# Will this change to a Trainium2 kernel pass its check?

The kernel runs 3 model parts in a row (tinystar, lstm, stablelm) on the 8 cores of one Trainium2 chip. It is written with Tile and Bass and kept as a source tree under src/, which a build step joins into one file. The check builds it, runs it in the instruction-level simulator with the race detector on, and compares the outputs with a reference. The source before the change passes.

## The change

~~~diff
--- a/src/common/stream.py
+++ b/src/common/stream.py
@@ -1,5 +1,6 @@
 RING = 10
 RUN, LONG = 512, 1536
+PAUSE = 600
 def split(out, in_, n):
     return [(out[:, i:i + n], in_[:, i:i + n]) for i in range(0, out.shape[1], n)]
 class Load:
@@ -33,6 +34,9 @@
         self.loads, self.sent = [], 0
     def add(self, loads):
         self.loads += loads
+    def behind(self, s, lane, n):
+        s.sp.wait(lane, n)
+        self.lanes.nc.sync.nop(cycle_cnt=PAUSE)
     def pump(self, s, n=1):
         for load in self.loads[self.sent:self.sent + n]:
             lane = self.rings[self.sent % RING]
--- a/src/duet.py
+++ b/src/duet.py
@@ -90,22 +90,22 @@
         low, high, y0, y1 = (0, 1), (2, 3), list(self.outputs.y0.values()), self.outputs.y1
         return (
             (self.second_drive, self.pump(3), self.drive(1, low), self.warm(2), self.turn(6)),
-            (self.drive(1, high), self.own_inputs, self.pump(2), self.drive(2, low), self.own_rows(0), self.first_rows(0), self.warm(4, 7), self.decode.prepare,
+            (self.drive(1, high), self.own_inputs, self.pump(3), self.drive(2, low), self.own_rows(0), self.first_rows(0), self.warm(4, 7), self.decode.prepare,
              self.turn(6)),
             (self.pump(2), self.drive(2, high), self.drive(3, low + high), self.fold(2)),
-            (self.pump(2), self.turned, self.qkv(0), self.qkv(1), self.own_rows(2), self.stored(*y0[:2])),
-            (self.own_columns, self.pump(4), self.rotate, self.own_rows(3), self.queries, self.scores(0), self.rows(0), self.scores(1)),
-            (self.pump(3), self.scores(2), self.qkv(2), self.rows(1), self.weigh(0), self.scores(3), self.weigh(1), self.rows(2), self.spread(0),
-             self.stored(*y0[2:4])),
-            (self.pump(1), self.mixed(0), self.rows(3), self.spread(1), self.weigh(2), self.mixed(1), self.weigh(3), self.spread(2), self.own_rows(4)),
-            (self.taken(0), self.finished(0), self.mixed(2), self.spread(3), self.own_rows(5), self.mixed(3), self.stored(*y0[4:], *y1[:2])),
+            (self.pump(3), self.turned, self.qkv(0), self.qkv(1), self.stored(*y0[:2])),
+            (self.own_columns, self.pump(3), self.rotate, self.qkv(2), self.queries, self.scores(0), self.rows(0)),
+            (self.pump(3), self.scores(1), self.own_rows(2), self.weigh(0), self.scores(2), self.rows(1), self.spread(0), self.weigh(1), self.stored(*y0[2:4])),
+            (self.pump(2), self.scores(3), self.rows(2), self.mixed(0), self.rows(3), self.weigh(2), self.spread(1), self.own_rows(3)),
+            (self.mixed(1), self.taken(0), self.finished(0), self.weigh(3), self.spread(2), self.mixed(2), self.spread(3), self.mixed(3), self.own_rows(4, 5),
+             self.stored(*y0[4:], y1[0])),
         )
     def sends(self):
         ls, sl, out = self.ls, self.sl, self.outputs
         first = lambda n, *rows: [lambda: self.exchange.to_first(*(out.rows(ls, i) for i in rows), kept=[out.tokens(ls, n)])]
         store = lambda *ns: [lambda: out.store_tokens(*ns)]
-        behind = (first(0), first(1), [], first(2) + store(0, 1), first(3, 0), first(4) + store(2, 3), first(5, 1),
-                  store(4, 5) + [lambda i=i: out.store_rows(i) for i in range(2)])
+        behind = (first(0), first(1), [], first(2) + store(0, 1), first(3, 0), first(4) + store(2, 3), first(5),
+                  store(4, 5) + [lambda: out.store_rows(0)])
         return [([lambda: self.exchange.gather(sl.x[:], ls.first[:])] if n == 2 else [], b) for n, b in enumerate(behind)]
     def run(self, outputs):
         self.outputs = outputs
@@ -115,7 +115,7 @@
             start.start_state(s, arena, c, ls)
             c.table(s, Act.Exp)
         for n, (pieces, sends) in enumerate(zip(self.pieces(), self.sends())):
-            steps.run(lanes, arena, c, ls, n, self.exchange, pieces, sends, ahead.get(n, {}))
+            steps.run(lanes, arena, c, ls, n, self.stream, self.exchange, pieces, sends, ahead.get(n, {}))
             if n == 2:
                 with Section(lanes, "statistics") as s:
                     heads.statistics(s, sl)
@@ -130,11 +130,11 @@
             self.exchange.gather(sl.mixall[half][:].rearrange("p r u b -> p r (u b)"), sl.mixt[half][:].rearrange("p u b -> p (u b)"))
         output.run(lanes, arena, sl, 0)
         output.run(lanes, arena, sl, 1)
-        rows = [outputs.rows(ls, i) for i in (2, 3)]
+        rows = [outputs.rows(ls, i) for i in (1, 2, 3)]
         last = [(sl.y2all[half][part], sl.y2[half][part], lambda r, half=half, part=part: sl.y2all[half][part, r, :], range(8))
                 for half, part in enumerate((slice(0, 64), slice(64, 128)))]
-        self.exchange.to_first(rows[0], last[0], rows[1], last[1], settle=ls.y0[:])
-        for i in (2, 3):
+        self.exchange.to_first(*rows[:2], last[0], rows[2], last[1], settle=ls.y0[:])
+        for i in (1, 2, 3):
             outputs.store_rows(i)
         for half in range(2):
             outputs.store_last(sl.y2all[half], half)
--- a/src/lstm/steps.py
+++ b/src/lstm/steps.py
@@ -1,6 +1,6 @@
 from src.common.order import Section
 from src.lstm import cell
-def run(lanes, arena, c, p, n, exchange, pieces, sends, ahead):
+def run(lanes, arena, c, p, n, stream, exchange, pieces, sends, ahead):
     i, t = divmod(n, 2)
     with Section(lanes, f"step{n}") as s:
         s.early(s.pe, arena.pairs[cell.PAIR[i]])
@@ -21,8 +21,7 @@
         s.give(p.w_back.name, s.pe)
         s.done(s.pe, p.w_back, state, arena.pairs[cell.PAIR[i]])
         s.stated = s.dve.n
-        s.sp.wait(s.dve, s.stated)
-        lanes.nc.sync.nop(cycle_cnt=600)
+        stream.behind(s, s.dve, s.stated)
         for piece in pieces:
             piece(s)
     for send in sends[0]:
--- a/src/schedule.py
+++ b/src/schedule.py
@@ -24,15 +24,15 @@
     slots = ts.slots.tensors
     for i, load in enumerate(values[12:]):
         load.over(sl.keys[i])
-    for i, slot in ((0, 5), (2, 2), (4, 3), (6, 4)):
+    for i, slot in ((0, 1), (2, 2), (4, 3), (6, 4)):
         for load in values[i:i + 2]:
             load.over(slots[slot])
     w_back, w_in, h0a, h0b, c0, b_in, b_out, w_own = lstm_load.loads(ins, c, ls)
-    for slot, loads in ((0, w_q), (1, w_k), (6, (c0, *w_v))):
+    for slot, loads in ((0, w_q), (5, w_k), (6, (c0, *w_v))):
         for load in loads:
             load.over(slots[slot])
-    return [*first, *second[:3], w_back, w_in, h0a, h0b, b_in, b_out, w_own, *second[3:], c0, *values[:2], *keys[:12], *w_q, *keys[12:15], *w_v, *w_k,
-            keys[15], *values[2:12], *w_o, *values[12:]]
+    return [*first, *second[:3], w_back, w_in, h0a, h0b, b_in, b_out, w_own, *second[3:], c0, *w_k, *keys[:12], *w_q, *keys[12:15], *w_v,
+            keys[15], *values[:12], w_o[0], *values[12:], w_o[1]]
 def run(tc, ins, outs):
     nc = tc.nc
     arena, lanes = Arena(nc), Lanes(tc, DMAS)
--- a/src/stablelm/plan.py
+++ b/src/stablelm/plan.py
@@ -2,7 +2,7 @@
 from src.common.norm import STATS
 from src.stablelm.config import BATCH, CHUNK, GROUPS, HALF, HEADS, KT, OWN, PER, ROT, RUN
 KB = 1024
-VALUES = (("ring", 45 * KB), ("ring", 18 * KB), ("ring", 27 * KB), ("ring", 36 * KB), ("raw", 0), ("ring", 0), ("keys", 0), ("keys", 8 * KB))
+VALUES = (("ring", 9 * KB), ("ring", 18 * KB), ("ring", 27 * KB), ("ring", 36 * KB), ("raw", 0), ("ring", 0), ("keys", 0), ("keys", 8 * KB))
 class Plan:
     def __init__(self, arena):
         const = arena.region("const", skip=14 * KB + 512)
@@ -16,8 +16,8 @@
         self.stack = const.take("sl_stack", [P, OWN // HEADS], BF16)
         self.place = const.take("sl_place", [P, PER], F32)
         self.quarter = const.take("sl_quarter", [P, GROUPS], F32)
-        self.w = [arena.region("ring", skip=skip * KB).take(f"sl_w{n}", [P, KT, OWN], BF16) for n, skip in (("q", 0), ("k", 9), ("v", 54))]
-        self.w_o = arena.region("ring", skip=9 * KB).take("sl_w_o", [P, KT, OWN], BF16)
+        self.w = [arena.region("ring", skip=skip * KB).take(f"sl_w{n}", [P, KT, OWN], BF16) for n, skip in (("q", 0), ("k", 45), ("v", 54))]
+        self.w_o = arena.region("ring", skip=45 * KB).take("sl_w_o", [P, KT, OWN], BF16)
         keys = arena.region("keys")
         self.keys = [keys.take(f"sl_k{i}", [P, CHUNK, P, 2], BF16) for i in range(BATCH // CHUNK)]
         keys = arena.region("keys", skip=P)
@@ -30,7 +30,10 @@
         self.mv = early.take("sl_mv", [P, 2], F32)
         self.rstd = early.take("sl_rstd", [P, 1], F32)
         self.stat = early.take("sl_stat", [P, 8, GROUPS], F32)
-        self.ht = arena.region("act", skip=26112).take("sl_ht", [P, KT // 2, P], BF16)
+        early = arena.region("act", skip=26112)
+        self.ht = early.take("sl_ht", [P, KT // 2, P], BF16)
+        self.m1 = early.take("sl_m1", [P, HEADS, P], BF16)
+        self.mix32 = early.take("sl_mix32", [P, OWN], F32)
         early = arena.region("act", skip=26112 + 4 * KB)
         self.qkv = early.take("sl_qkv", [P, 3 * OWN], F32)
         self.rot = early.take("sl_rot", [P, 2, 8 * 2 * ROT], F32)
@@ -48,8 +51,6 @@
         self.conv = dead.take("sl_conv", [P, 2, P], F32)
         assert dead.at <= arena.region("const", skip=11 * KB).at
         late = arena.region("act", skip=16 * KB)
-        self.m1 = late.take("sl_m1", [P, HEADS, P], BF16)
-        self.mix32 = late.take("sl_mix32", [P, OWN], F32)
         self.mixb = late.take("sl_mixb", [P, OWN], BF16)
         self.mixt = [late.take(f"sl_mixt{i}", [P, 2, P // 2], BF16) for i in range(2)]
         self.y2 = [late.take(f"sl_y2{i}", [P, OWN], BF16) for i in range(2)]
--- a/src/tinystar/layers.py
+++ b/src/tinystar/layers.py
@@ -1,16 +1,16 @@
 from src.tinystar import attend, ffn, project, start
 from src.tinystar.config import LAYERS
 def run(lanes, arena, c, p, stream, exchange, ins, vectors, y, beside):
-    gap = start.run(lanes, arena, c, p, stream, ins, *vectors, beside.vectors)
+    gap = start.run(lanes, arena, c, p, stream, ins, *vectors)
     for l in range(LAYERS):
         project.run(lanes, arena, c, p, l, stream, ((5, 0), (2, 3))[l])
         exchange.gather(p.kvall[l][:], p.kv[:])
         if l == 0:
-            start.later(lanes, arena, c, p, gap)
+            start.later(lanes, arena, c, p, gap, beside.vectors)
         attend.run(lanes, arena, c, p, l, stream, (10, 12)[l])
         if l == 0:
             start.second_vectors(lanes, arena, c, p, beside.columns)
             ffn.run(lanes, arena, c, p, l, stream, exchange, (1, 1, 0), lambda s: attend.clear(s, p))
         else:
-            ffn.run(lanes, arena, c, p, l, stream, exchange, (2, 5, 2), beside.hidden, y, beside.wait, beside.hand_over)
+            ffn.run(lanes, arena, c, p, l, stream, exchange, (2, 5, 0), beside.hidden, y, beside.wait, beside.hand_over)
 
--- a/src/tinystar/project.py
+++ b/src/tinystar/project.py
@@ -68,7 +68,7 @@
         tiles = normed(s, arena, c, p, l, G_A, B_A, x, columns)
         s.done(s.dve, p.mv, p.xn, x)
         keys_values(s, arena, p, l, tiles)
-        s.sp.wait(s.dve, s.dve.n)
+        stream.behind(s, s.dve, s.dve.n)
         stream.pump(s, loads[0])
         s.done(s.pe, p.xn, c.ident)
         w = p.slots.take()
--- a/src/tinystar/start.py
+++ b/src/tinystar/start.py
@@ -26,7 +26,7 @@
     s.done(s.dve, gap, p.mask, c.core)
     s.done(s.act, p.maskt, arena.pairs[3])
     s.done(s.pe, arena.pairs[3])
-def run(lanes, arena, c, p, stream, ins, vectors, others, more):
+def run(lanes, arena, c, p, stream, ins, vectors, others):
     nc = lanes.nc
     gap = arena.region("act", skip=36 * 1024).take("gap", [P, 2 * P], F32)
     gaps(nc, gap)
@@ -46,11 +46,11 @@
         load.other_vectors(s, ins, p, 0, others)
         load.first_vectors(s, ins, p, 1, others)
         load.other_vectors(s, ins, p, 1, others)
-        more(s)
     return gap
-def later(lanes, arena, c, p, gap):
+def later(lanes, arena, c, p, gap, more):
     with Section(lanes, "masks") as s:
         masks(s, arena, c, p, gap)
+        more(s)
         s.done(s.pe, p.mask, c.ident)
 def second_vectors(lanes, arena, c, p, more):
     with Section(lanes, "vectors") as s:
~~~

## Review

The change moves sl_m1 and sl_mix32 from the region at act plus 16 KB to the one at 26112, and moves slots of the ring. In src/stablelm/plan.py, the file of those hunks: which tiles share the act and ring bytes with them, and at which offsets?

~~~text
$ cat -n src/stablelm/plan.py | sed -n '1,65p'
1	from src.common.types import BF16, F32, P
2	from src.common.norm import STATS
3	from src.stablelm.config import BATCH, CHUNK, GROUPS, HALF, HEADS, KT, OWN, PER, ROT, RUN
4	KB = 1024
5	VALUES = (("ring", 45 * KB), ("ring", 18 * KB), ("ring", 27 * KB), ("ring", 36 * KB), ("raw", 0), ("ring", 0), ("keys", 0), ("keys", 8 * KB))
6	class Plan:
7	    def __init__(self, arena):
8	        const = arena.region("const", skip=14 * KB + 512)
9	        self.rows = const.take("sl_rows", [2 * KT, P], BF16)
10	        self.gain = const.take("sl_gain", [P, KT], F32)
11	        self.shift = const.take("sl_shift", [P, KT], BF16)
12	        self.shifted = const.take("sl_shifted", [P, 6], F32)
13	        self.bias = const.take("sl_bias", [P, 3 * OWN], BF16)
14	        self.cs16 = const.take("sl_cs16", [P, 4, ROT], BF16)
15	        self.cs = const.take("sl_cs", [P, 4, ROT], F32)
16	        self.stack = const.take("sl_stack", [P, OWN // HEADS], BF16)
17	        self.place = const.take("sl_place", [P, PER], F32)
18	        self.quarter = const.take("sl_quarter", [P, GROUPS], F32)
19	        self.w = [arena.region("ring", skip=skip * KB).take(f"sl_w{n}", [P, KT, OWN], BF16) for n, skip in (("q", 0), ("k", 9), ("v", 54))]
20	        self.w_o = arena.region("ring", skip=9 * KB).take("sl_w_o", [P, KT, OWN], BF16)
21	        keys = arena.region("keys")
22	        self.keys = [keys.take(f"sl_k{i}", [P, CHUNK, P, 2], BF16) for i in range(BATCH // CHUNK)]
23	        keys = arena.region("keys", skip=P)
24	        self.raw = [keys.take(f"sl_raw{i}", [P, CHUNK, RUN], BF16) for i in range(BATCH // CHUNK)]
25	        places = [(name, skip + at) for name, skip in VALUES for at in (0, 4 * KB)]
26	        self.values = [arena.region(name, skip=skip).take(f"sl_v{i}", [P, CHUNK, RUN], BF16) for i, (name, skip) in enumerate(places)]
27	        early = arena.region("act")
28	        self.x = early.take("sl_x", [P, 8, P // 2 + STATS], F32)
29	        self.xown = early.take("sl_xown", [P, OWN], BF16)
30	        self.mv = early.take("sl_mv", [P, 2], F32)
31	        self.rstd = early.take("sl_rstd", [P, 1], F32)
32	        self.stat = early.take("sl_stat", [P, 8, GROUPS], F32)
33	        self.ht = arena.region("act", skip=26112).take("sl_ht", [P, KT // 2, P], BF16)
34	        early = arena.region("act", skip=26112 + 4 * KB)
35	        self.qkv = early.take("sl_qkv", [P, 3 * OWN], F32)
36	        self.rot = early.take("sl_rot", [P, 2, 8 * 2 * ROT], F32)
37	        self.qd = early.take("sl_qd", [P, OWN], BF16)
38	        self.qx = early.take("sl_qx", [P, 2, HEADS, BATCH], BF16)
39	        assert early.at <= arena.region("act", skip=36 * KB).at
40	        late = arena.region("act", skip=8 * KB)
41	        self.y2all = [late.take(f"sl_y2all{i}", [P, 8, OWN], BF16) for i in range(2)]
42	        self.xn = arena.region("act", skip=43904).take("sl_xn", [P, HALF], BF16)
43	        dead = arena.region("const", skip=2 * KB)
44	        self.scores = dead.take("sl_scores", [P, GROUPS, P], F32)
45	        self.back = dead.take("sl_back", [P, GROUPS, P], BF16)
46	        self.weights = dead.take("sl_weights", [P, GROUPS, P], BF16)
47	        self.px = [dead.take(f"sl_px{g}", [P, 2, 8, PER], BF16) for g in range(GROUPS)]
48	        self.conv = dead.take("sl_conv", [P, 2, P], F32)
49	        assert dead.at <= arena.region("const", skip=11 * KB).at
50	        late = arena.region("act", skip=16 * KB)
51	        self.m1 = late.take("sl_m1", [P, HEADS, P], BF16)
52	        self.mix32 = late.take("sl_mix32", [P, OWN], F32)
53	        self.mixb = late.take("sl_mixb", [P, OWN], BF16)
54	        self.mixt = [late.take(f"sl_mixt{i}", [P, 2, P // 2], BF16) for i in range(2)]
55	        self.y2 = [late.take(f"sl_y2{i}", [P, OWN], BF16) for i in range(2)]
56	        late = arena.region("act", skip=3 * KB)
57	        self.mixall = [late.take(f"sl_mixall{i}", [P, 8, 2, P // 2], BF16) for i in range(2)]
~~~

The lines show sl_m1 first at 16 KB before the change and sl_qkv at 26112 plus 4 KB; the hunks put sl_m1 after sl_ht at 26112 and leave sl_mixb first at 16 KB. Sizes need HEADS and OWN. From the hunks of src/duet.py: where do spread, mixed and queries go?

~~~text
$ cat -n src/duet.py | sed -n '1,80p'
1	from src.common import norm
2	from src.common.order import Section
3	from src.common.types import Act
4	from src.common.warm import warm
5	from src.lstm import cell, project, start, steps
6	from src.lstm.config import FORGET, IN
7	from src.stablelm import attend, heads, load, output
8	class Early:
9	    def __init__(self, lanes, arena, c, ls, sl, keys, ins, vectors):
10	        self.arena, self.c, self.ls, self.sl, self.keys, self.ins, self.lane = arena, c, ls, sl, keys, ins, vectors
11	    def vectors(self, s):
12	        load.small(s, self.ins, self.sl, self.lane)
13	    def columns(self, s):
14	        load.columns(s, self.arena, self.c, self.sl, 4)
15	    def hidden(self, s):
16	        self.keys.turn(s, 20)
17	    def wait(self, s):
18	        heads.shift(s, self.arena, self.c, self.sl, 0, 4)
19	        heads.fold(s, self.sl, 0)
20	    def hand_over(self, s, ready):
21	        start.turned(s, self.arena, self.c, self.ls, ready)
22	class Duet:
23	    def __init__(self, lanes, arena, c, ls, sl, keys, stream, exchange):
24	        self.lanes, self.arena, self.c, self.ls, self.sl, self.stream, self.exchange = lanes, arena, c, ls, sl, stream, exchange
25	        self.keys, self.decode, self.own = keys, attend.Decode(lanes.nc, arena, c, sl), lanes.dma()
26	    def turn(self, n):
27	        return lambda s: self.keys.turn(s, n)
28	    def pump(self, n, behind=False):
29	        def piece(s):
30	            if behind:
31	                s.sp.wait(s.dve, s.dve.n)
32	            self.stream.pump(s, n)
33	        return piece
34	    def drive(self, i, quarters, step=(0, 1)):
35	        return lambda s: cell.drive(s, self.arena, self.ls, i, quarters, step)
36	    def second_drive(self, s):
37	        self.drive(0, range(4), (1,))(s)
38	    def shift(self, s):
39	        for n in (1, 2):
40	            heads.shift(s, self.arena, self.c, self.sl, n, 3 + n)
41	    def fold(self, n):
42	        return lambda s: heads.fold(s, self.sl, n)
43	    def warm(self, n, bank=5):
44	        def piece(s):
45	            warm(s, self.arena, bank, self.c.ident[:], self.ls.w_back[:, 0, :], n)
46	            s.done(s.pe, self.c.ident)
47	        return piece
48	    def stored(self, *tensors):
49	        return lambda s: s.hold(s.dve, s.stated, *tensors)
50	    def own_inputs(self, s):
51	        project.own_columns(s, self.c, self.ls, s.dve)
52	    def own_rows(self, *steps):
53	        def piece(s):
54	            for n in steps:
55	                project.rows(s, self.arena, self.c, self.ls, n, 7, s.act)
56	        return piece
57	    def first_rows(self, n):
58	        return lambda s: project.first_rows(s, self.arena, self.ls, n, 6)
59	    def own_columns(self, s):
60	        load.own_input(s, self.c, self.sl, self.own)
61	    def qkv(self, part):
62	        return lambda s: heads.project(s, self.arena, self.c, self.sl, part)
63	    def rotate(self, s):
64	        heads.rotate(s, self.sl)
65	    def queries(self, s):
66	        heads.spread(s, self.arena, self.c, self.sl, self.decode)
67	    def scores(self, g):
68	        return lambda s: self.decode.scores(s, g)
69	    def rows(self, *groups):
70	        return lambda s: self.decode.rows(s, *groups)
71	    def weigh(self, g):
72	        return lambda s: self.decode.weigh(s, g)
73	    def spread(self, g):
74	        return lambda s: self.decode.spread(s, g)
75	    def mixed(self, g):
76	        return lambda s: self.decode.mix(s, g)
77	    def taken(self, half):
78	        def piece(s):
79	            self.decode.take(s, 2 * half)
80	            self.decode.take(s, 2 * half + 1)
~~~

The lines of src/stablelm/plan.py left the element sizes open. From self.qkv and self.m1 there: which code reads and writes sl_m1 and sl_mix32 and reads sl_qkv, and in which pieces of the stablelm attention?

~~~text
$ cat -n src/stablelm/attend.py | sed -n '70,149p'
70	        s.dve.wait_self()
71	        s.dve.mark(nc.vector.reciprocal(col(4), col(4)))
72	        s.dve.wait_self()
73	        s.dve.mark(nc.vector.tensor_scalar(p.weights[:, g, :], p.weights[:, g, :], col(4), None, Alu.mult))
74	        s.dve.mark(nc.vector.tensor_tensor(col(5), col(2), col(4), Alu.mult))
75	        s.dve.wait_self()
76	        s.dve.mark(nc.vector.transpose(p.back[:, g, :], p.weights[:, g, :]))
77	        s.dve.wait_self()
78	        src = p.back[:, g, :].rearrange("p (r s b) -> p r s b", r=2, s=2)
79	        out = p.px[g][:].rearrange("p r (h s) b -> p h r s b", s=2)
80	        s.act.wait(s.dve, s.dve.n)
81	        for h in range(HEADS):
82	            rows = slice(h * PER, (h + 1) * PER)
83	            moves.copy(s, s.dve if h < 2 else s.act, out[rows, h], src[rows])
84	        for lane in (s.act, s.dve):
85	            self.note(s, lane, "spread", g)
86	            s.done(lane, p.stat, p.weights, p.back, p.px[g])
87	    def mix(self, s, g):
88	        nc, p, bank = self.nc, self.p, MIX[g]
89	        s.claim(s.pe, bank)
90	        self.follow(s, s.pe, "spread", g)
91	        ps = self.arena.bank(bank)[:, 0:8 * PER]
92	        for b in range(g * PER, (g + 1) * PER):
93	            values, at = p.values[b // CHUNK], b % PER * 8
94	            s.arrived(s.pe, values)
95	            for pair in range(2):
96	                last = nc.tensor.matmul(ps[:, at:at + 8], lhsT=values[:, b % CHUNK, pair * P:(pair + 1) * P], rhs=p.px[g][:, pair, :, b % PER],
97	                                        start=at == 0 and pair == 0, stop=b % PER == PER - 1 and pair == 1, skip_group_check=True)
98	        s.pe.mark(last)
99	        self.note(s, s.pe, "mixed", g)
100	        s.done(s.pe, p.px[g], self.arena.pairs[bank // 2], *p.values[PARTS * g:PARTS * (g + 1)])
101	    def take(self, s, g):
102	        p, pair = self.p, self.arena.pairs[MIX[g] // 2]
103	        src = self.arena.bank(MIX[g])[:, 0:8 * PER].rearrange("p (b h s) -> p s h b", h=HEADS, s=2)
104	        for t, lane in enumerate((s.act, s.dve)):
105	            rows = slice(t * E, (t + 1) * E)
106	            self.follow(s, lane, "mixed", g)
107	            moves.copy(s, lane, p.m1[rows, :, g * PER:(g + 1) * PER], src[rows, t])
108	            self.note(s, lane, "taken", g)
109	            s.give(MIX[g], lane)
110	            s.done(lane, p.m1, pair)
111	    def new_weights(self, s, half):
112	        rows = slice(half * 64, half * 64 + 64)
113	        for g in (2 * half, 2 * half + 1):
114	            self.follow(s, s.dve, "spread", g)
115	        s.dve.wait_self()
116	        s.claim(s.pe, 6)
117	        s.give(6, s.dve, regroup(s, self.p, self.arena.bank(6), self.p.stat[:, 5, :], self.p.stat[:, 6, :], half, rows))
118	    def finish(self, s, half):
119	        nc, p = self.nc, self.p
120	        rows = slice(half * 64, half * 64 + 64)
121	        for g in (2 * half, 2 * half + 1):
122	            self.follow(s, s.pe, "taken", g)
123	        s.claim(s.pe, 2 + half)
124	        ps = self.arena.bank(2 + half)[rows, 0:OWN]
125	        for h in range(HEADS):
126	            last = nc.tensor.matmul(ps[:, h * E:(h + 1) * E], lhsT=p.m1[:, h, rows], rhs=p.stack[:], start=h == 0, stop=h == 3, skip_group_check=True)
127	        n = s.pe.mark(last)
128	        s.done(s.pe, self.arena.pairs[1])
129	        heads = lambda t: t.rearrange("p (h e) -> p h e", e=E)
130	        new = heads(p.qkv[rows, 2 * OWN:])
131	        s.claim(s.dve, "qkv")
132	        s.dve.wait_self()
133	        s.dve.mark(nc.vector.tensor_tensor(heads(p.mix32[rows, :]), new, p.stat[rows, 6, :].unsqueeze(2).to_broadcast([64, HEADS, E]), Alu.mult))
134	        s.dve.wait_self()
135	        s.dve.wait(s.pe, n)
136	        n = s.dve.mark(nc.vector.tensor_tensor(p.mixb[rows, :], p.mix32[rows, :], ps, Alu.add))
137	        s.done(s.dve, self.arena.pairs[1])
138	        s.claim(s.pe, 7)
139	        s.pe.wait(s.dve, n)
140	        out = self.arena.bank16(7)[:, 0:P]
141	        n = moves.turn(s, self.c, out, [p.mixb[rows, u * P:(u + 1) * P] for u in range(2)], rows)
142	        s.give(7, s.dve, moves.copy_after(s, s.dve, p.mixt[half][:].rearrange("p u b -> p (u b)"), out, (s.pe, n)))
143	        s.done(s.pe, p.m1, p.stack, p.mixb, self.c.ident, self.arena.pairs[3])
144	        s.alone(self.c, s.dve, p.mixt[half])
145	        s.done(s.dve, p.mix32, p.mixb, p.stat, p.qkv, self.arena.pairs[3])
~~~

The lines show m1 written by ACT and DVE in take, read by PE in finish, and mix32 written beside reads of qkv; all share one region. Which regions and slots lie in act and ring?

~~~text
$ grep -rnE '^[A-Z0-9, ]+ = |region\(|def (region|take|pairs|bank)|slots = |Slots\(' src
src/main.py:2:EIGHT = ("core_a", "core_b", "hbm")
src/duet.py:77:    def taken(self, half):
src/outputs.py:4:TOKENS = ((0, 1), (2, 3), (4,), (5,), (6,), (7,))
src/tinystar/config.py:1:LAYERS = 2
src/tinystar/config.py:2:TOKENS, D, HEADS, E, FFN = 1024, 768, 12, 64, 3072
src/tinystar/config.py:3:KT = D // 128
src/tinystar/config.py:4:UT = FFN // 2 // 128
src/tinystar/config.py:5:BLOCKS = UT // KT
src/tinystar/config.py:6:EPS = 1e-5
src/tinystar/config.py:7:SCALE = 0.125
src/tinystar/config.py:8:NEG = -1e30
src/tinystar/config.py:9:JT = 8
src/tinystar/config.py:10:PARTS = (slice(0, 512), slice(512, D))
src/tinystar/config.py:11:GROUPS, PER = 3, 4
src/tinystar/config.py:12:ROWS = 32
src/tinystar/config.py:14:VECTORS = 49
src/tinystar/start.py:31:    gap = arena.region("act", skip=36 * 1024).take("gap", [P, 2 * P], F32)
src/tinystar/plan.py:6:        act = arena.region("act")
src/tinystar/plan.py:11:        act = arena.region("act", skip=12 * 1024)
src/tinystar/plan.py:35:        self.tokens = arena.region("act", skip=37 * 1024).take("ts_tokens", [P, D], BF16)
src/tinystar/plan.py:36:        const = arena.region("const", skip=2048)
src/tinystar/plan.py:38:        late = arena.region("act", skip=43904)
src/tinystar/plan.py:46:        ring = arena.region("ring")
src/tinystar/plan.py:47:        self.slots = Slots([ring.take(f"ts_w{i}", [P, 6, D], BF16) for i in range(7)])
src/tinystar/ffn.py:15:def bank(arena, h):
src/tinystar/attend.py:6:FIRST = {3: 0, 2: 6, 1: 2, 0: 2}
src/tinystar/attend.py:7:LATER = {3: 0, 1: 2, 2: 0, 0: 2}
src/tinystar/attend.py:8:UNITS = ((6, 7), (4, 5), (3,), (2,), (1,), (0,))
src/schedule.py:17:SENDS = 2 + 2 * 2 + 2 + STEPS + 6 + 1 + STEPS // 2 + 2 + 2 + 1
src/schedule.py:18:DMAS = RING + 5
src/schedule.py:24:    slots = ts.slots.tensors
src/common/norm.py:4:STATS = 6
src/common/arena.py:2:KB = 1024
src/common/arena.py:3:SIZES = {F32: 4, BF16: 2, U8: 1}
src/common/arena.py:4:REGIONS = {
src/common/arena.py:11:END = 160 * KB + 47616 + 128
src/common/arena.py:15:    def take(self, name, shape, dtype):
src/common/arena.py:31:    def region(self, name, skip=0):
src/common/arena.py:34:    def bank(self, i, n=1):
src/common/arena.py:37:    def bank16(self, i, n=1):
(103 lines in all)
~~~

The sequence of run in src/duet.py was cut at line 80. From self.pieces there: in which order do the remaining lines run finished, sends and the stores?

~~~text
$ cat -n src/duet.py | sed -n '80,145p'
80	            self.decode.take(s, 2 * half + 1)
81	            self.decode.new_weights(s, half)
82	        return piece
83	    def finished(self, half):
84	        return lambda s: self.decode.finish(s, half)
85	    def ahead(self):
86	        return {0: {FORGET: (self.shift, self.fold(1))}, 2: {FORGET: (self.own_rows(1),), IN: (self.first_rows(1),)}}
87	    def turned(self, s):
88	        heads.turned(s, self.arena, self.c, self.sl)
89	    def pieces(self):
90	        low, high, y0, y1 = (0, 1), (2, 3), list(self.outputs.y0.values()), self.outputs.y1
91	        return (
92	            (self.second_drive, self.pump(3), self.drive(1, low), self.warm(2), self.turn(6)),
93	            (self.drive(1, high), self.own_inputs, self.pump(2), self.drive(2, low), self.own_rows(0), self.first_rows(0), self.warm(4, 7), self.decode.prepare,
94	             self.turn(6)),
95	            (self.pump(2), self.drive(2, high), self.drive(3, low + high), self.fold(2)),
96	            (self.pump(2), self.turned, self.qkv(0), self.qkv(1), self.own_rows(2), self.stored(*y0[:2])),
97	            (self.own_columns, self.pump(4), self.rotate, self.own_rows(3), self.queries, self.scores(0), self.rows(0), self.scores(1)),
98	            (self.pump(3), self.scores(2), self.qkv(2), self.rows(1), self.weigh(0), self.scores(3), self.weigh(1), self.rows(2), self.spread(0),
99	             self.stored(*y0[2:4])),
100	            (self.pump(1), self.mixed(0), self.rows(3), self.spread(1), self.weigh(2), self.mixed(1), self.weigh(3), self.spread(2), self.own_rows(4)),
101	            (self.taken(0), self.finished(0), self.mixed(2), self.spread(3), self.own_rows(5), self.mixed(3), self.stored(*y0[4:], *y1[:2])),
102	        )
103	    def sends(self):
104	        ls, sl, out = self.ls, self.sl, self.outputs
105	        first = lambda n, *rows: [lambda: self.exchange.to_first(*(out.rows(ls, i) for i in rows), kept=[out.tokens(ls, n)])]
106	        store = lambda *ns: [lambda: out.store_tokens(*ns)]
107	        behind = (first(0), first(1), [], first(2) + store(0, 1), first(3, 0), first(4) + store(2, 3), first(5, 1),
108	                  store(4, 5) + [lambda i=i: out.store_rows(i) for i in range(2)])
109	        return [([lambda: self.exchange.gather(sl.x[:], ls.first[:])] if n == 2 else [], b) for n, b in enumerate(behind)]
110	    def run(self, outputs):
111	        self.outputs = outputs
112	        lanes, arena, c, ls, sl, ahead = self.lanes, self.arena, self.c, self.ls, self.sl, self.ahead()
113	        start.send_inputs(ls, self.exchange)
114	        with Section(lanes, "start_state") as s:
115	            start.start_state(s, arena, c, ls)
116	            c.table(s, Act.Exp)
117	        for n, (pieces, sends) in enumerate(zip(self.pieces(), self.sends())):
118	            steps.run(lanes, arena, c, ls, n, self.exchange, pieces, sends, ahead.get(n, {}))
119	            if n == 2:
120	                with Section(lanes, "statistics") as s:
121	                    heads.statistics(s, sl)
122	                norm.power(lanes, c, sl, self.exchange.cc.last_trigger)
123	                with Section(lanes, "centre") as s:
124	                    heads.centre(s, sl)
125	        with Section(lanes, "mix") as s:
126	            self.taken(1)(s)
127	            self.finished(1)(s)
128	            self.own_rows(6, 7)(s)
129	        for half in range(2):
130	            self.exchange.gather(sl.mixall[half][:].rearrange("p r u b -> p r (u b)"), sl.mixt[half][:].rearrange("p u b -> p (u b)"))
131	        output.run(lanes, arena, sl, 0)
132	        output.run(lanes, arena, sl, 1)
133	        rows = [outputs.rows(ls, i) for i in (2, 3)]
134	        last = [(sl.y2all[half][part], sl.y2[half][part], lambda r, half=half, part=part: sl.y2all[half][part, r, :], range(8))
135	                for half, part in enumerate((slice(0, 64), slice(64, 128)))]
136	        self.exchange.to_first(rows[0], last[0], rows[1], last[1], settle=ls.y0[:])
137	        for i in (2, 3):
138	            outputs.store_rows(i)
139	        for half in range(2):
140	            outputs.store_last(sl.y2all[half], half)
~~~

The printed lines left KT, OWN and the act neighbours open and, with the hunk, showed own_rows(2) to own_rows(4) in later steps and own_rows(5) later within step 7. From ls.y0 and project.rows in src/duet.py: where does src/lstm/plan.py place its tiles in act and ring, and what do they share?

~~~text
$ cat -n src/lstm/plan.py | sed -n '1,50p'
1	from src.common.types import BF16, F32, P
2	from src.common.norm import STATS
3	from src.lstm.config import AHEAD, FT, HID, KT, PER, SEQS, STEPS
4	class Plan:
5	    def inputs(self, n, k):
6	        src = self.xt[0] if n == 0 else self.xt[1]
7	        return src[:].rearrange("p r (n f b) -> p n f r b", f=FT, b=PER)[:, max(n - 1, 0), k]
8	    def __init__(self, arena):
9	        early = arena.region("act", skip=3072)
10	        self.xt = [early.take(f"ls_xt{i}", [P, 8, n * FT * PER], BF16) for i, n in enumerate(AHEAD)]
11	        act = arena.region("act", skip=12 * 1024)
12	        self.state = [act.take(f"ls_state{i}", [P, KT, SEQS], BF16) for i in range(STEPS)]
13	        h0t = act.at
14	        self.h0t = act.take("ls_h0t", [P, KT, SEQS], BF16)
15	        self.xown = arena.place("ls_xown", [P, STEPS, SEQS], BF16, h0t)
16	        act = arena.region("act", skip=36 * 1024)
17	        self.send = [act.take(f"ls_send{i}", [P, SEQS], BF16) for i in range(2)]
18	        self.cell = [act.take(f"ls_cell{i}", [P, SEQS], F32) for i in range(2)]
19	        self.gate = act.take("ls_gate", [P, 4, SEQS], F32)
20	        self.prod = act.take("ls_prod", [P, 2, SEQS], F32)
21	        self.xsend = act.take("ls_xsend", [P, STEPS, FT, PER], BF16)
22	        self.y1 = [act.take(f"ls_y1{i}", [SEQS, 2, P], BF16) for i in range(4)]
23	        self.y0 = arena.region("act", skip=46080).take("y0", [P, FT * P], BF16)
24	        const = arena.region("const", skip=11 * 1024)
25	        self.w_own = const.take("ls_w_own", [P, KT, P], BF16)
26	        self.b_out = const.take("ls_b_out", [P, P], BF16)
27	        self.b_in = const.take("ls_b_in", [4, P], BF16)
28	        self.b_gate = const.take("ls_b_gate", [P, 4], F32)
29	        self.natural = const.take("ls_natural", [SEQS, SEQS], BF16)
30	        raw = arena.region("raw")
31	        self.w_in = raw.take("ls_w_in", [P, KT, 4 * P], BF16)
32	        self.w_back = raw.take("ls_w_back", [P, KT, 4 * P], BF16)
33	        keys = arena.region("keys", skip=60 * 1024 + P)
34	        self.h0 = [keys.take(f"ls_h0{i}", [SEQS, HID // 2], BF16) for i in range(2)]
35	        late = arena.region("ring", skip=62 * 1024)
36	        self.c0 = late.take("ls_c0", [SEQS, P], BF16)
37	        self.first = late.take("ls_first", [P, P // 2 + STATS], F32)
~~~

From self.ht, self.m1 and self.mix32 in src/stablelm/plan.py: what do KT, OWN, BATCH, HEADS, HALF, CHUNK and PER equal?

~~~text
$ grep -rnE '^(from|[A-Z][A-Z0-9_, ]*) ?=|p\.(ht|qkv|rot|qd|qx)\b|sl\.(ht|qkv|xn)\b|def ' src/stablelm
src/stablelm/config.py:1:BATCH, D, HEADS, E, PAST = 128, 2048, 4, 64, 128
src/stablelm/config.py:2:HALF = D // 2
src/stablelm/config.py:3:KT = D // 128
src/stablelm/config.py:4:OWN = HEADS * E
src/stablelm/config.py:5:RUN = 4 * E
src/stablelm/config.py:6:GROUPS, PER = 4, 32
src/stablelm/config.py:7:CHUNK = 8
src/stablelm/config.py:8:PARTS = PER // CHUNK
src/stablelm/config.py:9:ROT = 8
src/stablelm/config.py:10:EPS = 1e-6
src/stablelm/config.py:11:SCALE = 0.125
src/stablelm/output.py:4:def run(lanes, arena, p, half):
src/stablelm/plan.py:4:KB = 1024
src/stablelm/plan.py:5:VALUES = (("ring", 45 * KB), ("ring", 18 * KB), ("ring", 27 * KB), ("ring", 36 * KB), ("raw", 0), ("ring", 0), ("keys", 0), ("keys", 8 * KB))
src/stablelm/plan.py:7:    def __init__(self, arena):
src/stablelm/attend.py:5:SCORES = MIX = (2, 3, 0, 1)
src/stablelm/attend.py:7:    def __init__(self, nc, arena, c, p):
src/stablelm/attend.py:10:    def note(self, s, lane, *key):
src/stablelm/attend.py:12:    def follow(self, s, lane, *key):
src/stablelm/attend.py:15:    def prepare(self, s):
src/stablelm/attend.py:16:        for t in (self.p.qx, *self.p.px):
src/stablelm/attend.py:20:        s.done(s.act, self.p.qx, self.c.ones, *self.p.px)
src/stablelm/attend.py:21:    def scores(self, s, g):
src/stablelm/attend.py:31:                last = nc.tensor.matmul(ps[:, :, b % PER], lhsT=keys[:, b % CHUNK, :, t], rhs=p.qx[:, t, :, b], start=b % PER + t == 0,
src/stablelm/attend.py:37:        s.done(s.pe, p.qx, self.arena.pairs[bank // 2], *p.keys[PARTS * g:PARTS * (g + 1)])
src/stablelm/attend.py:38:    def turned_scores(self, g):
src/stablelm/attend.py:40:    def rows(self, s, *groups):
src/stablelm/attend.py:51:    def weigh(self, s, g):
src/stablelm/attend.py:65:    def spread(self, s, g):
src/stablelm/attend.py:87:    def mix(self, s, g):
src/stablelm/attend.py:101:    def take(self, s, g):
src/stablelm/attend.py:111:    def new_weights(self, s, half):
src/stablelm/attend.py:118:    def finish(self, s, half):
src/stablelm/attend.py:130:        new = heads(p.qkv[rows, 2 * OWN:])
src/stablelm/attend.py:145:        s.done(s.dve, p.mix32, p.mixb, p.stat, p.qkv, self.arena.pairs[3])
src/stablelm/load.py:6:def small(s, ins, p, lane):
src/stablelm/load.py:15:def columns(s, arena, c, p, bank):
src/stablelm/load.py:35:def cache(tensors, src, copies):
src/stablelm/load.py:38:def weights(ins, p):
src/stablelm/load.py:42:def own_input(s, c, p, lane):
(69 lines in all)
~~~

From self.own_rows in src/duet.py, which the change moves by step and which calls project.rows with bank 7: what does project.rows read, which tile does it write for each n, and which waits does it hold?

~~~text
$ cat -n src/lstm/project.py | sed -n '1,55p'
1	import concourse.bass as bass
2	from src.common import moves
3	from src.common.norm import beside, features
4	from src.common.types import P
5	from src.lstm.config import AHEAD, FT, KT, PER, SEQS
6	FIRST = (slice(0, SEQS), slice(SEQS, P))
7	def own_columns(s, c, p, lane):
8	    copy = s.lanes.nc.scalar.copy if lane is s.act else s.lanes.nc.vector.tensor_copy
9	    for i, n in enumerate(AHEAD):
10	        src = p.xt[i][:].rearrange("p r (n f b) -> p n f r b", f=FT, b=PER)[:, :, bass.ds(c.pid % FT, 1)]
11	        out = p.xown[:, i:i + n, :].rearrange("p n (f r b) -> p n f r b", f=1, r=8)
12	        lane.mark(copy(out, src))
13	    lane.mark(copy(p.natural[:].rearrange("p (b r) -> p r b", r=8), c.ident[0:SEQS, 0:SEQS].rearrange("p (r b) -> p r b", r=8)))
14	    s.give(p.xown.name, lane)
15	    s.hand(lane, p.xown, p.natural)
16	    s.done(lane, c.ident, *p.xt)
17	def rows(s, arena, c, p, n, bank, lane):
18	    nc, i, t = s.lanes.nc, *divmod(n, 2)
19	    ps = arena.bank(bank)[0:SEQS, 0:P]
20	    s.claim(s.pe, bank, p.xown.name)
21	    for k in range(KT):
22	        nc.tensor.matmul(ps, lhsT=p.state[n][:, k, :], rhs=p.w_own[:, k, :], start=k == 0, stop=False)
23	    nc.tensor.matmul(ps, lhsT=p.xown[:, n, :], rhs=c.ident[:], start=False, stop=False)
24	    k = s.pe.mark(nc.tensor.matmul(ps, lhsT=c.ones[:, 0:SEQS], rhs=p.b_out[:], start=False, stop=True))
25	    s.done(s.pe, p.w_own, p.state[n], p.xown, p.b_out, c.ident, c.ones, arena.pairs[bank // 2])
26	    k = moves.copy_after(s, lane, p.y1[i][:, t, :], ps, (s.pe, k))
27	    s.give(bank, lane, k)
28	    s.give(("rows", n), lane, k)
29	    s.hand(lane, p.y1[i])
30	    s.done(lane, arena.pairs[bank // 2])
31	def first_rows(s, arena, p, n, bank):
32	    nc, part = s.lanes.nc, FIRST[n]
33	    ps = arena.bank(bank)[part, 0:P]
34	    s.claim(s.pe, bank, ("rows", n))
35	    n = s.pe.mark(nc.tensor.matmul(ps, lhsT=p.natural[:, 0:part.stop - part.start], rhs=p.y1[0][:, n, :], start=True, stop=True))
36	    out = p.first[part, :]
37	    s.give(bank, s.dve, moves.copy_after(s, s.dve, features(out), ps, (s.pe, n)))
38	    s.dve.wait_self()
39	    s.dve.mark(nc.vector.bn_stats(beside(out), features(out)))
40	    s.hand(s.pe, p.y1[0])
41	    s.done(s.pe, p.natural, arena.pairs[bank // 2])
42	    s.hand(s.dve, p.first)
43	    s.done(s.dve, arena.pairs[bank // 2])
~~~

KT 16, OWN 256 and HEADS 4 put sl_m1 at 28160, sl_mix32 at 29184 ending at 30208, where sl_qkv begins: no shared byte. The ls_state tiles begin at 12288. From STEPS, SEQS, KT and p.state: what are the sizes, and who reads each state?

~~~text
$ grep -rnE '^[A-Z][A-Za-z0-9_, ]* = |\.state\[|\bstate\b|h0t|\.xown' src/lstm
src/lstm/config.py:1:STEPS, SEQS, HID = 8, 96, 1024
src/lstm/config.py:2:KT = HID // 128
src/lstm/config.py:3:FT = 6
src/lstm/config.py:4:FIRST_I, PER = 32, 12
src/lstm/config.py:5:IN, FORGET, CELL, OUT = range(4)
src/lstm/config.py:6:AHEAD = (1, STEPS - 1)
src/lstm/start.py:29:    moves.copy_after(s, s.dve, by_core(p.h0t[:]), natural(ps[:, 0:KT * SEQS]), (s.pe, n))
src/lstm/start.py:30:    s.hand(s.dve, p.h0t)
src/lstm/project.py:6:FIRST = (slice(0, SEQS), slice(SEQS, P))
src/lstm/project.py:11:        out = p.xown[:, i:i + n, :].rearrange("p n (f r b) -> p n f r b", f=1, r=8)
src/lstm/project.py:14:    s.give(p.xown.name, lane)
src/lstm/project.py:15:    s.hand(lane, p.xown, p.natural)
src/lstm/project.py:20:    s.claim(s.pe, bank, p.xown.name)
src/lstm/project.py:22:        nc.tensor.matmul(ps, lhsT=p.state[n][:, k, :], rhs=p.w_own[:, k, :], start=k == 0, stop=False)
src/lstm/project.py:23:    nc.tensor.matmul(ps, lhsT=p.xown[:, n, :], rhs=c.ident[:], start=False, stop=False)
src/lstm/project.py:25:    s.done(s.pe, p.w_own, p.state[n], p.xown, p.b_out, c.ident, c.ones, arena.pairs[bank // 2])
src/lstm/cell.py:3:PAIR = (0, 1, 0, 2)
src/lstm/cell.py:4:ORDER = (FORGET, IN, CELL, OUT)
src/lstm/cell.py:25:def back(s, arena, p, i, t, q, state):
src/lstm/cell.py:27:        last = s.lanes.nc.tensor.matmul(gate(arena, i, t, q), lhsT=p.w_back[:, k, q * P:(q + 1) * P], rhs=state[:, k, :],
src/lstm/plan.py:12:        self.state = [act.take(f"ls_state{i}", [P, KT, SEQS], BF16) for i in range(STEPS)]
src/lstm/plan.py:13:        h0t = act.at
src/lstm/plan.py:14:        self.h0t = act.take("ls_h0t", [P, KT, SEQS], BF16)
src/lstm/plan.py:15:        self.xown = arena.place("ls_xown", [P, STEPS, SEQS], BF16, h0t)
src/lstm/steps.py:9:        state = p.state[n - 1] if n else p.h0t
src/lstm/steps.py:12:                cell.back(s, arena, p, 0, 0, q, state)
src/lstm/steps.py:19:            return s.pe.mark(cell.back(s, arena, p, i, t, q, state))
src/lstm/steps.py:22:        s.done(s.pe, p.w_back, state, arena.pairs[cell.PAIR[i]])
src/lstm/steps.py:30:    exchange.gather(p.state[n][:], p.send[t][:])
~~~

SEQS 96 gives 1536 bytes a state; state 2 is 15360 to 16896 and state 3 to 18432. New sl_mixb, sl_mixt, sl_y2 lie there at 16384 to 18432, and finished(0) follows own_rows(2) and own_rows(3). From outputs.rows in src/duet.py: where do src/outputs.py's y0 and y1 lie?

~~~text
$ cat -n src/outputs.py | sed -n '1,60p'
1	from src.common.types import BF16, P
2	from src.lstm.config import SEQS, STEPS
3	from src.tinystar.config import D
4	TOKENS = ((0, 1), (2, 3), (4,), (5,), (6,), (7,))
5	class Outputs:
6	    def __init__(self, nc, outs, pid):
7	        self.nc, self.outs, self.pid = nc, outs, pid
8	        self.y0 = {cores: nc.dram_tensor(f"y0all{cores[0]}", [P, len(cores), D], BF16) for cores in TOKENS}
9	        self.y1 = [nc.dram_tensor(f"y1all{i}", [SEQS, 2, 8 * P], BF16) for i in range(STEPS // 2)]
10	    def buffers(self):
11	        return [t[:, :, :] for t in (*self.y0.values(), *self.y1)]
12	    def tokens(self, ls, n):
13	        cores = TOKENS[n]
14	        return self.y0[cores][:, :, :], ls.y0[:], lambda r: self.y0[cores][:, r - cores[0], :], cores
15	    def rows(self, ls, i):
16	        return self.y1[i][:, :, :], ls.y1[i][:], lambda r: self.y1[i][:, :, r * P:(r + 1) * P], range(8)
17	    def store_tokens(self, *ns):
18	        for n in ns:
19	            cores = TOKENS[n]
20	            rows = self.outs[0].rearrange("(i c) d -> i c d", c=8)[:, cores[0]:cores[-1] + 1, :]
21	            self.nc.sync.dma_start(out=rows, in_=self.y0[cores][:, :, :], max_dma_last_dim=512, cond=self.pid < 1)
22	    def store_rows(self, i):
23	        for t in range(2):
24	            first = (2 * i + t) * SEQS
25	            rows = self.outs[1][first:first + SEQS, :].rearrange("(b r) n -> r b n", r=8)
26	            self.nc.sync.dma_start(out=rows, in_=self.y1[i][:, t, :].rearrange("(r b) n -> r b n", r=8), cond=self.pid < 1)
27	    def store_last(self, y2, half):
28	        rows = slice(half * 64, half * 64 + 64)
29	        self.nc.scalar.dma_start(out=self.outs[2][rows, :], in_=y2[rows].rearrange("b r n -> b (r n)"), cond=self.pid < 1)
~~~

Both y0 and y1 receive into DRAM tensors in src/outputs.py. From the hunk of src/schedule.py: which slots do values, w_q and w_k replace, and in what load sequence?

~~~text
$ cat -n src/schedule.py | sed -n '1,72p'
1	from src.common.arena import Arena
2	from src.common.consts import Consts
3	from src.common.exchange import Exchange
4	from src.common.order import Lanes
5	from src.common.stream import RING, Stream, split
6	from src.duet import Duet, Early
7	from src.outputs import Outputs
8	from src.lstm import load as lstm_load
9	from src.lstm.config import STEPS
10	from src.lstm.plan import Plan as LstmPlan
11	from src.stablelm import load as stablelm_load
12	from src.stablelm.keys import Keys
13	from src.stablelm.plan import Plan as StablelmPlan
14	from src.tinystar import layers as tinystar
15	from src.tinystar import load as tinystar_load
16	from src.tinystar.plan import Plan as TinystarPlan
17	SENDS = 2 + 2 * 2 + 2 + STEPS + 6 + 1 + STEPS // 2 + 2 + 2 + 1
18	DMAS = RING + 5
19	def all_loads(ins, c, ts, ls, sl):
20	    first, second = tinystar_load.loads(ins, ts, 0), tinystar_load.loads(ins, ts, 1)
21	    keys = stablelm_load.cache(sl.raw, ins["stablelm_k_past"], lambda out, src: split(out, src, 4))
22	    values = stablelm_load.cache(sl.values, ins["stablelm_v_past"], lambda out, src: split(out, src, 4))
23	    w_q, w_k, w_v, w_o = stablelm_load.weights(ins, sl)
24	    slots = ts.slots.tensors
25	    for i, load in enumerate(values[12:]):
26	        load.over(sl.keys[i])
27	    for i, slot in ((0, 5), (2, 2), (4, 3), (6, 4)):
28	        for load in values[i:i + 2]:
29	            load.over(slots[slot])
30	    w_back, w_in, h0a, h0b, c0, b_in, b_out, w_own = lstm_load.loads(ins, c, ls)
31	    for slot, loads in ((0, w_q), (1, w_k), (6, (c0, *w_v))):
32	        for load in loads:
33	            load.over(slots[slot])
34	    return [*first, *second[:3], w_back, w_in, h0a, h0b, b_in, b_out, w_own, *second[3:], c0, *values[:2], *keys[:12], *w_q, *keys[12:15], *w_v, *w_k,
35	            keys[15], *values[2:12], *w_o, *values[12:]]
36	def run(tc, ins, outs):
37	    nc = tc.nc
38	    arena, lanes = Arena(nc), Lanes(tc, DMAS)
39	    ts, ls, sl = TinystarPlan(arena), LstmPlan(arena), StablelmPlan(arena)
40	    stream = Stream(lanes)
41	    def first(s, c):
42	        tinystar_load.first(s, ins, c, ts, lanes.dma())
43	    c = Consts(lanes, arena, first, (*ts.rows, ls.b_out, sl.bias))
44	    outputs = Outputs(nc, outs, c.pid)
45	    stream.add(all_loads(ins, c, ts, ls, sl))
46	    keys, vectors = Keys(sl), [lanes.dma() for _ in range(2)]
47	    buffers = [*(t[:] for t in (*ts.kvall, *ts.htx, ts.partx, *ls.xt, *ls.state, sl.x, *sl.mixall, *sl.y2all)), *outputs.buffers()]
48	    with Exchange(tc, SENDS, buffers) as exchange:
49	        tinystar.run(lanes, arena, c, ts, stream, exchange, ins, vectors, ls.y0, Early(lanes, arena, c, ls, sl, keys, ins, vectors[1]))
50	        Duet(lanes, arena, c, ls, sl, keys, stream, exchange).run(outputs)
~~~

By the hunk of src/schedule.py, the new w_k takes slot 5 and values 0 and 1 slot 1. Line 49 passes vectors[1] both as others and to Early, so load.small, called by more(s), shares that lane. In src/tinystar/start.py: does a wait for the earlier vectors stand before or after the moved more(s)?

~~~text
$ cat -n src/tinystar/start.py | sed -n '1,75p'
1	from src.common import moves, norm
2	from src.common.order import Section
3	from src.common.types import F32, P, Alu
4	from src.common.warm import warm
5	from src.tinystar import load
6	from src.tinystar.config import E, EPS, NEG, PARTS, ROWS
7	def gaps(nc, gap):
8	    for g in range(P // ROWS):
9	        nc.gpsimd.iota(gap[ROWS * g:ROWS * (g + 1), :], [[-128, 2], [-1, 8], [-8, 16]], base=0, channel_multiplier=8,
10	                       allow_small_or_imprecise_dtypes=True)
11	def rows_beyond(s, p):
12	    nc = s.lanes.nc
13	    s.dve.mark(nc.vector.memset(p.qt[E:P, :, :], 0.0))
14	    s.dve.mark(nc.vector.memset(p.kt[E:P, :, :], 1.0))
15	    s.dve.mark(nc.vector.memset(p.vt[:, :, E:], 1.0))
16	    s.done(s.dve, p.qt, p.kt, p.vt)
17	def masks(s, arena, c, p, gap):
18	    nc = s.lanes.nc
19	    s.dve.mark(nc.vector.tensor_scalar(gap[:], gap[:], c.core[:, 0:1], 0.0, Alu.add, Alu.is_ge))
20	    s.dve.wait_self()
21	    n = s.dve.mark(nc.vector.tensor_scalar(p.mask[:], gap[:], 1.0, -NEG, Alu.subtract, Alu.mult))
22	    s.pe.wait(s.dve, n)
23	    ps = arena.bank16(6)[:, 0:2 * P]
24	    n = moves.turn(s, c, ps, [p.mask[:, j * P:(j + 1) * P] for j in range(2)])
25	    moves.copy_after(s, s.act, p.maskt[:].rearrange("p j n -> p (j n)"), ps, (s.pe, n))
26	    s.done(s.dve, gap, p.mask, c.core)
27	    s.done(s.act, p.maskt, arena.pairs[3])
28	    s.done(s.pe, arena.pairs[3])
29	def run(lanes, arena, c, p, stream, ins, vectors, others, more):
30	    nc = lanes.nc
31	    gap = arena.region("act", skip=36 * 1024).take("gap", [P, 2 * P], F32)
32	    gaps(nc, gap)
33	    with Section(lanes, "start") as s:
34	        load.first_vectors(s, ins, p, 0, vectors, nc.scalar)
35	        stream.pump(s, 1)
36	        c.load_core(s)
37	        stream.pump(s, 1)
38	        rows_beyond(s, p)
39	        s.pe.wait(s.dve, s.dve.n - 2)
40	        warm(s, arena, 0, c.ident[E:P, :], p.qt[E:P, 0, :], 8)
41	        s.done(s.pe, p.qt)
42	        norm.stats(s, [p.tokens[:, part] for part in PARTS], p, EPS)
43	        s.dve.mark(nc.vector.engine_nop())
44	        s.done(s.dve, p.tokens)
45	        s.done(s.pe, c.ident)
46	        load.other_vectors(s, ins, p, 0, others)
47	        load.first_vectors(s, ins, p, 1, others)
48	        load.other_vectors(s, ins, p, 1, others)
49	        more(s)
50	    return gap
51	def later(lanes, arena, c, p, gap):
52	    with Section(lanes, "masks") as s:
53	        masks(s, arena, c, p, gap)
54	        s.done(s.pe, p.mask, c.ident)
55	def second_vectors(lanes, arena, c, p, more):
56	    with Section(lanes, "vectors") as s:
57	        load.other_columns(s, p, 0)
58	        load.other_columns(s, p, 1)
59	        load.first_columns(s, arena, c, p, 1, 5)
60	        s.done(s.pe, arena.pairs[2], c.ident)
61	        s.done(s.dve, arena.pairs[2])
62	        more(s)
~~~

The lines show more(s) moved from after the vector loads in start to later, before the waits of second_vectors, if other_columns waits there, which was not read. load.small, stream.pump, Exchange.to_first and project in heads were not opened.

## Verdict

1. The change delays own_rows(2) to own_rows(5), moves sl_m1 and sl_mix32, swaps ring slots, delays rows 1 and moves load.small.
2. Heaviest risk: lstm/plan.py:11-12 with SEQS 96, KT 8 gives 1536 bytes a state: state 2 is 15360-16896, state 3 16896-18432. The new sl_mixb, sl_mixt and sl_y2 fill 16384-18432. own_rows(2) is in step 5, own_rows(3) in step 6, finished(0) in step 7. finish makes DVE wait for a later PE matmul before mixb (attend.py:135-136). States 4 and 5, read afterwards, begin at 18432. Closed.
3. mix32 leaves the states: xown ends at 26112, ht at 28160, m1 at 29184, mix32 at 30208, where sl_qkv begins. Closed among these; older tinystar tiles there were not read, likely dead.
4. Each weigh, spread, mixed and taken still follows what it needs in the piece list. scores(3) precedes rows(3), and mixed(1) precedes taken(0).
5. w_k takes slot 5, w_o its 45 KB after qkv(1); values 0 and 1 take slot 1. Two pumps leave tinystar, two join the duet (17 to 19). Ring-lane waits were not read: open, likely harmless.
6. y1 receives in DRAM (outputs.py:9). to_first's count and load.small's shared lane remain open, likely harmless, since calls keep their kind.

Forecast: passes.

## The check

~~~text
tile_stack_tinystar_lstm_stablelm.py: 35 modules, 1795 lines
Relative error of output 0 in the simulator: 4.566e-03
Relative error of output 1 in the simulator: 4.889e-03
Relative error of output 2 in the simulator: 6.002e-03
1 passed
~~~

## What the pass rests on

The kernel passed; the safety likely rests on own_rows(3) preceding finished(0). From arena.region in src/stablelm/plan.py: does src/common/arena.py treat overlapping tensors as tracked tiles, which could turn a late read into a refusal at the build?

~~~text
$ cat -n src/common/arena.py | sed -n '1,60p'
1	from src.common.types import BF16, F32, P, U8
2	KB = 1024
3	SIZES = {F32: 4, BF16: 2, U8: 1}
4	REGIONS = {
5	    "const": (0, 17 * KB),
6	    "act": (17 * KB, 47616),
7	    "ring": (17 * KB + 47616, 63 * KB),
8	    "raw": (80 * KB + 47616, 16 * KB),
9	    "keys": (96 * KB + 47616, 64 * KB + 128),
10	}
11	END = 160 * KB + 47616 + 128
12	class Region:
13	    def __init__(self, arena, name, start, size):
14	        self.arena, self.name, self.at, self.end = arena, name, start, start + size
15	    def take(self, name, shape, dtype):
16	        size = SIZES[dtype]
17	        for n in shape[1:]:
18	            size *= n
19	        at = self.at
20	        self.at += -(-size // 32) * 32
21	        assert self.at <= self.end, f"{name} ends {self.at - self.end} bytes behind region {self.name}"
22	        return self.arena.place(name, shape, dtype, at)
23	class Arena:
24	    def __init__(self, nc):
25	        self.nc = nc
26	        self.base = -(-nc.sbuf_base // 32) * 32
27	        self.slab = nc.alloc_sbuf_tensor("arena", [P, END + 32], U8)
28	        self.pairs = [nc.alloc_psum_tensor(f"banks{2 * i}{2 * i + 1}", [P, 1024], F32) for i in range(4)]
29	    def place(self, name, shape, dtype, at):
30	        return self.nc.alloc_sbuf_tensor_at(name, list(shape), dtype, offset=self.base + at)
31	    def region(self, name, skip=0):
32	        start, size = REGIONS[name]
33	        return Region(self, name, start + skip, size - skip)
34	    def bank(self, i, n=1):
35	        first = i % 2 * 512
36	        return self.pairs[i // 2][:, first:first + 512 * n]
37	    def bank16(self, i, n=1):
38	        return self.bank(i, n).bitcast(BF16)
~~~

From s.done, s.claim and s.hold in src/duet.py and src/lstm/project.py: how does src/common/order.py place the accesses of a section?

~~~text
$ cat -n src/common/order.py | sed -n '1,80p'
1	class Lane:
2	    def __init__(self, engine, sem):
3	        self.engine, self.sem, self.n, self.seen = engine, sem, 0, {}
4	    def mark(self, inst, by=1):
5	        inst.then_inc(self.sem, by)
6	        self.n += by
7	        return self.n
8	    def wait(self, other, n):
9	        if n > self.seen.get(other, 0):
10	            self.engine.wait_ge(other.sem, n)
11	            self.seen[other] = n
12	    def wait_self(self):
13	        self.wait(self, self.n)
14	class Lanes:
15	    def __init__(self, tc, dmas):
16	        nc = tc.nc
17	        self.tc, self.nc = tc, nc
18	        self.spare = [tc.alloc_semaphore(f"dma{i}") for i in range(dmas)]
19	        self.pe = Lane(nc.tensor, tc.alloc_semaphore("lane_pe"))
20	        self.act = Lane(nc.scalar, tc.alloc_semaphore("lane_act"))
21	        self.dve = Lane(nc.vector, tc.alloc_semaphore("lane_dve"))
22	        self.pool = Lane(nc.gpsimd, tc.alloc_semaphore("lane_pool"))
23	        self.sp = Lane(nc.sync, None)
24	        self.dmas = []
25	    def dma(self):
26	        lane = Lane(None, self.spare.pop(0))
27	        self.dmas.append(lane)
28	        return lane
29	class Section:
30	    def __init__(self, lanes, name):
31	        self.lanes, self.name, self.keys, self.credits, self.arrivals = lanes, name, {}, {}, {}
32	        self.ends, self.hands, self.banks = {}, [], {}
33	        self.pe, self.act, self.dve, self.pool, self.sp = lanes.pe, lanes.act, lanes.dve, lanes.pool, lanes.sp
34	    def _all(self):
35	        return [self.pe, self.act, self.dve, self.pool, self.sp, *self.lanes.dmas]
36	    def __enter__(self):
37	        for lane in self._all():
38	            lane.n, lane.seen = 0, {}
39	        self.guard = self.lanes.tc.tile_critical(name=self.name, done=self.keys)
40	        self.guard.__enter__()
41	        return self
42	    def done(self, lane, *tensors):
43	        self.banks.update({(lane, t.name): (lane.n, t) for t in tensors if t.name.startswith("banks")})
44	        self.ends.setdefault(lane, {}).update((t.name, t) for t in tensors if not t.name.startswith("banks"))
45	    def hand(self, lane, *tensors, skip=0):
46	        self.hands.append((lane, lane.n + skip, tensors))
47	    def alone(self, c, lane, *tensors):
48	        self.hand(lane, *tensors)
49	        lane.mark(lane.engine.copy(c.spark[:], c.minus_half[:]) if lane is self.act else lane.engine.engine_nop())
50	    def hold(self, lane, n, *tensors):
51	        self.hands.append((lane, n, tensors))
52	        self.early(self.sp, *tensors)
53	    def early(self, lane, *tensors):
54	        lane.engine.clobber_nop([lane.engine.lower_ap(t[:]) for t in tensors])
55	    def give(self, what, lane, n=None):
56	        self.credits.setdefault(what, []).append((lane, lane.n if n is None else n))
57	    def claim(self, lane, *what):
58	        for one in what:
59	            for other, n in self.credits.pop(one, ()):
60	                lane.wait(other, n)
61	    def arrived(self, lane, tensor):
62	        for dma, n in self.arrivals.get(tensor.name, ()):
63	            lane.wait(dma, n)
64	    def load(self, lane, out, in_, *tensors, engine=None, run=None):
65	        cap = {"max_dma_last_dim": run} if run else {}
66	        n = lane.mark((engine or self.lanes.nc.sync).dma_start(out=out, in_=in_, **cap), 16)
67	        if tensors:
68	            self.done(lane, *tensors)
69	        return n
70	    def __exit__(self, *args):
71	        if args[0] is None:
72	            for (lane, _), (n, bank) in self.banks.items():
73	                self.keys.setdefault((lane.sem, n), []).append(bank[:])
74	            for lane, n, tensors in self.hands:
75	                self.keys.setdefault((lane.sem, min(n, lane.n)), []).extend(t[:] for t in tensors)
76	            for lane in self._all():
77	                if lane.n:
78	                    self.keys.setdefault((lane.sem, lane.n), []).extend(t[:] for t in self.ends.get(lane, {}).values())
79	        return self.guard.__exit__(*args)
~~~

The lines show fixed offsets with no overlap refusal in arena.py, and explicit lane waits inside a section. Bank 7 is given by DVE after the mixt copy and claimed by own_rows. What does the check report when own_rows(3) alone moves behind finished(0)?

The order of own_rows(3) in step 6 before finished(0) in step 7 guards ls_state3 at act 16896-18432. The new sl_mixt0 lies at 16896-17152, and finished(0) writes it. With own_rows(3) behind finished(0), its PE matmul claims bank 7 after the DVE copy into sl_mixt0, so it reads the first columns of state 3 from bytes that now belong to sl_mixt0. The waits order the two accesses, so it should fail as a bad read and not as a race.

~~~diff
--- a/src/duet.py
+++ b/src/duet.py
@@ -96,8 +96,8 @@
             (self.pump(3), self.turned, self.qkv(0), self.qkv(1), self.stored(*y0[:2])),
             (self.own_columns, self.pump(3), self.rotate, self.qkv(2), self.queries, self.scores(0), self.rows(0)),
             (self.pump(3), self.scores(1), self.own_rows(2), self.weigh(0), self.scores(2), self.rows(1), self.spread(0), self.weigh(1), self.stored(*y0[2:4])),
-            (self.pump(2), self.scores(3), self.rows(2), self.mixed(0), self.rows(3), self.weigh(2), self.spread(1), self.own_rows(3)),
-            (self.mixed(1), self.taken(0), self.finished(0), self.weigh(3), self.spread(2), self.mixed(2), self.spread(3), self.mixed(3), self.own_rows(4, 5),
+            (self.pump(2), self.scores(3), self.rows(2), self.mixed(0), self.rows(3), self.weigh(2), self.spread(1)),
+            (self.mixed(1), self.taken(0), self.finished(0), self.own_rows(3), self.weigh(3), self.spread(2), self.mixed(2), self.spread(3), self.mixed(3), self.own_rows(4, 5),
              self.stored(*y0[4:], y1[0])),
         )
     def sends(self):
~~~

Likely a bad read: the simulator should stop with a message that a read of ls_state3 by a PE matmul potentially conflicts with sl_mixt0, at src/lstm/project.py:22; likely no race and no deadlock.

~~~text
tile_stack_tinystar_lstm_stablelm.py: 35 modules, 1795 lines
E   concourse.bass_interp.WorkerFailure: Worker process crashed during simulation: 1 (exit code 1), 2 (exit code 1), 3 (exit code 1), 4 (exit code 1), 5 (exit code 1), 7 (exit code 1), 8 (exit code 1)
E   Worker 1 raised RuntimeError: Attempt to read data for sbuf tensor timed_kernel/ls_state3_149 (id: 62) accessed memory that's potentially conflicting with
E     - timed_kernel/sl_mixt0_265 (debug: Some(OpDebugInfo(OpDebugInfoData { op_name: None, tensorizer_id: None, filename: Some("tile_stack_tinystar_lstm_stablelm.py"), lineno: Some(40), bass_funcname: Some("common_arena__Arena.place"), kernel_name: Some("test_tile_stack_tinystar_lstm_stablelm:timed_kernel"), 
E    [len(self.mem_ids) = 191]
E   caused by RuntimeError: in instruction I-4905: OpDebugInfo(OpDebugInfoData { op_name: None, tensorizer_id: None, filename: Some("tile_stack_tinystar_lstm_stablelm.py"), lineno: Some(415), bass_funcname: Some("lstm_project__rows"), kernel_name: Some("test_tile_stack_tinystar_lstm_stablelm:timed_kernel"), 
E   (The other workers' errors are in this exception's `raised`, and on stderr.)
1 failed
~~~

## Why

With SEQS 96 and KT 8, src/lstm/plan.py puts ls_state3 at act 16896 to 18432. The changed src/stablelm/plan.py puts sl_mixt0 at 16896 to 17152, inside it. The changed src/duet.py has own_rows(3), the last reader of that state, in step 6 and finished(0), which writes sl_mixt0, in step 7. That kernel passed. With own_rows(3) moved behind finished(0), worker 1 stopped in lstm_project__rows on a read of ls_state3 potentially conflicting with sl_mixt0. The runs do not isolate the ring slots, the new places of sl_m1 and sl_mix32, or the moved load.small. To carry away: in the source before the change and in the version that passed, own_rows for the state under sl_mixt0 (4, then 3) came before finished(0), and the run that reversed this for state 3 failed.

Read before the verdict: src/stablelm/plan.py:1-65, src/duet.py:1-80, src/stablelm/attend.py:70-149, src/duet.py:80-145, src/lstm/plan.py:1-50, src/lstm/project.py:1-55, src/outputs.py:1-60, src/schedule.py:1-72, src/tinystar/start.py:1-75.
